# Will this change to a Trainium2 kernel pass its check?

The kernel runs 3 model parts in a row (gptneo, yuan, nllbd) on the 8 cores of one Trainium2 chip. It is written with Tile and Bass and kept as a source tree under src/, which a build step joins into one file. The check builds it, runs it in the instruction-level simulator with the race detector on, and compares the outputs with a reference. The source before the change passes.

## The change

~~~diff
--- a/src/common/exchange.py
+++ b/src/common/exchange.py
@@ -12,18 +12,17 @@
 def scatter(core, out, parts, arrived, sent):
     slot = core.slot
     core.cc.remote_dma_broadcast_einops(out, parts, remote_sem=slot[arrived], local_sem=slot[sent], rearrange="R p S f -> S p R f")
-def to_first(core, sends):
+def to_first(core, out, own, ready, value, name, settle=()):
     pool, sem = core.nc.gpsimd, core.sem
+    pool.wait_ge(sem[ready], value)
     for arm in pool.switch_core_id():
         rank = arm.logical % 8
         first = logical_to_physical_core_id(arm.logical - rank, arm.node_id_4)
         to, mask = CoreAddress.from_physical(first), get_dma_mask_from_physical(int(arm) % 128, first)
-        for out, own, ready, value, arrived, left in sends:
-            pool.wait_ge(sem[ready], value)
-            if rank:
-                pool.remote_dma(out[:, rank], own, sem[arrived], sem[left], to.pnc, to.rid, mask)
-            else:
-                pool.tensor_copy(out[:, 0], own)
-        for out, own, ready, value, arrived, left in sends:
-            pool.wait_ge(sem[left if rank else arrived], mask.bit_count() if rank else FIRST_ARRIVED)
+        if rank:
+            pool.remote_dma(out[:, rank], own, sem[name + "_first"], sem[name + "_left"], to.pnc, to.rid, mask)
+        else:
+            pool.tensor_copy(out[:, 0], own)
+        for n in settle:
+            pool.wait_ge(sem[n + ("_left" if rank else "_first")], mask.bit_count() if rank else FIRST_ARRIVED)
 
--- a/src/nllbd/norm.py
+++ b/src/nllbd/norm.py
@@ -18,6 +18,8 @@
     dve.bn_stats(pay.bitcast(F32)[:, 64:70], x).then_inc(sem["n_pay"], 1)
     pool.wait_ge(sem["n_paye"], i + 1)
     pool.wait_ge(sem["n_pay"], i + 1)
+    if i == 1:
+        pool.wait_ge(sem["n_clear"], 2)
     gather(core, mem["n_got"].bitcast(F32), pay.bitcast(F32), f"n_pay_{SITES[i]}", "sent")
 def project(core, i):
     nc, mem, sem = core.nc, core.mem, core.sem
--- a/src/nllbd/plan.py
+++ b/src/nllbd/plan.py
@@ -3,7 +3,7 @@
 from src.yuan.plan import NEXT, SOURCES
 SEMS = ["n_rows", "n_rowe", "n_mem", "n_meme", "n_pay", "n_payt", "n_paye", "n_payc", "n_stat", "n_u", "n_post"]
 SEMS += ["n_flip", "n_flipe", "n_sc", "n_max", "n_exp", "n_prob", "n_pt", "n_pte", "n_ptv", "n_mix", "n_mixe", "n_x", "n_xc", "n_xs"]
-SEMS += ["n_ht", "n_hida", "n_hidv", "n_dn", "n_dna", "n_dnv", "n_y2", "n_y2e", "n_y1_left", "n_y2_left"]
+SEMS += ["n_ht", "n_hida", "n_hidv", "n_dn", "n_dna", "n_dnv", "n_y2", "n_y2e", "n_clear", "n_y1_left", "n_y2_left"]
 SLOTS = [f"n_pay_{s}" for s in SITES] + ["n_mix_a", "n_mix_c", "n_parts"]
 REMOTE = ["n_y1_first", "n_y2_first"]
 MEM, W_CK, W_CV = (SOURCES + i for i in range(3))
--- a/src/nllbd/reduce.py
+++ b/src/nllbd/reduce.py
@@ -15,13 +15,11 @@
     products.add(core, acc, [mem["n_parts"][:, r, :] for r in range(8)], stop=True).then_inc(sem["n_y2"], 1)
     dve.wait_ge(sem["n_y2"], 1)
     dve.tensor_copy(mem["n_y2_own"], acc).then_inc(sem["n_y2e"], 1)
-    y1 = (mem["y1"], mem["y1_own"], "y_y1", 2, "n_y1_first", "n_y1_left")
-    y2 = (mem["y2"], mem["n_y2_own"], "n_y2e", 1, "n_y2_first", "n_y2_left")
-    to_first(core, [y1, y2])
+    to_first(core, mem["y2"], mem["n_y2_own"], "n_y2e", 1, "n_y2", settle=("n_y1", "n_y2"))
     pool.wait_ge(sem["sent"], 144)
 def clear(core):
     pool, mem, sem = core.nc.gpsimd, core.mem, core.sem
     pool.wait_ge(sem["y_out"], 1)
     for name in ("y1", "y2"):
-        pool.memset(mem[name].bitcast(F32), 0.0)
+        pool.memset(mem[name].bitcast(F32), 0.0).then_inc(sem["n_clear"], 1)
 
--- a/src/schedule.py
+++ b/src/schedule.py
@@ -74,6 +74,7 @@
     stream.issue(core, core.nc.scalar, nllbd.late(core, "c"), nllbd.W_CO)
     sources.values(core)
     norms.project(core, 1)
+    output.send(core)
     queries.run(core, 1)
     attend.run(core, 1)
     prepare.row(core, 2, 0)
--- a/src/yuan/output.py
+++ b/src/yuan/output.py
@@ -1,6 +1,6 @@
 import concourse.bass as bass
 from src.common import products
-from src.common.exchange import ARRIVED
+from src.common.exchange import ARRIVED, to_first
 from src.common.stream import RING, RING_NAMES
 from src.yuan.plan import W_O
 def residual(core, pid):
@@ -23,4 +23,6 @@
     products.chain(core, acc, [(mix[:, k // 2, k % 2, :], w[:, k, :]) for k in range(16)], start=False).then_inc(sem["y_out"], 1)
     dve.wait_ge(sem["y_out"], c + 1)
     dve.tensor_copy(mem["y1_own"][:, 128 * c : 128 * c + 128], acc).then_inc(sem["y_y1"], 1)
+def send(core):
+    to_first(core, core.mem["y1"], core.mem["y1_own"], "y_y1", 2, "n_y1")
 
~~~

## Review

The diff moves the y1 send into output.send, called from src/schedule.py after norms.project(core, 1), and adds the semaphore n_clear. What stands before and after that call on the Pool engine, and where is reduce.clear called?

~~~text
$ cat -n src/schedule.py | sed -n '1,80p'
1	from src.common import consts, exchange, stream, vectors, warm
2	from src.gptneo import down, norm, reduce, up
3	from src.gptneo import plan as gptneo
4	from src.nllbd import attend, ffn, prepare, queries, residual, sources
5	from src.nllbd import norm as norms
6	from src.nllbd import plan as nllbd
7	from src.nllbd import reduce as total
8	from src.yuan import keys, output, project, rotary, scores, softmax, values
9	from src.yuan import plan as yuan
10	SEMS = consts.NAMES + stream.RING_NAMES + vectors.NAMES + gptneo.SEMS + yuan.SEMS + nllbd.SEMS
11	REMOTE = nllbd.REMOTE
12	SLOTS = exchange.SLOTS + gptneo.SLOTS + yuan.SLOTS + nllbd.SLOTS
13	def run(core):
14	    gptneo.load_input(core)
15	    vectors.load(core)
16	    mem, sync = core.mem, core.nc.sync
17	    stream.issue(core, sync, gptneo.stream(core), gptneo.UP)
18	    stream.issue(core, sync, yuan.stream(core, sync.partition_id(), nllbd.sources(core), nllbd.projections(core)), gptneo.END)
19	    consts.build(core)
20	    norm.run(core)
21	    pid = core.nc.gpsimd.partition_id()
22	    gptneo.own_input(core, pid)
23	    vectors.own_gains(core, pid)
24	    consts.build_late(core)
25	    up.run(core)
26	    vectors.spread_turns(core)
27	    down.run(core)
28	    reduce.send_parts(core)
29	    keys.transpose(core, range(0, 8))
30	    reduce.run(core)
31	    output.residual(core, pid)
32	    keys.transpose(core, range(8, 16))
33	    warm.run(core, 16, "y_sc0", mem["y_k0"][:, 0, :])
34	    project.run(core)
35	    rotary.turn(core)
36	    rotary.flip(core)
37	    for n in range(16, 32):
38	        scores.cached(core, 0, [2 * n - 32, 2 * n - 31])
39	        keys.transpose(core, [n])
40	    scores.new(core)
41	    rotary.expand(core, 1)
42	    softmax.run(core, 0)
43	    scores.cached(core, 1, range(16))
44	    softmax.new_value(core, 0)
45	    sources.flip(core)
46	    scores.cached(core, 1, range(16, 32))
47	    sources.keys(core)
48	    values.run(core, 0, range(2))
49	    softmax.run(core, 1)
50	    values.close(core, 0)
51	    softmax.new_value(core, 1)
52	    values.run(core, 1, range(3))
53	    values.close(core, 1)
54	    values.send(core)
55	    prepare.row(core, 0, 0)
56	    warm.run(core, 3, "warm", core.mem["y_v1"][:, 0, :])
57	    output.run(core, 0)
58	    norms.send(core, 0, core.mem["y1_own"][:, 0:128], core.mem["y1_own"][:, 0:128])
59	def decode(core):
60	    mem = core.mem
61	    w = mem["n_w_qkv"].rearrange("p r n -> p (r n)")[:, 0:512]
62	    stream.issue(core, core.nc.scalar, nllbd.late(core, "a"), nllbd.W_O)
63	    prepare.row(core, 0, 1)
64	    norms.project(core, 0)
65	    total.clear(core)
66	    queries.run(core, 0)
67	    attend.run(core, 0)
68	    prepare.row(core, 1, 0)
69	    prepare.row(core, 1, 1)
70	    output.run(core, 1)
71	    residual.add(core, 0)
72	    norms.send(core, 1, mem["n_x"], mem["n_x_bf"])
73	    residual.keep(core, 0)
74	    stream.issue(core, core.nc.scalar, nllbd.late(core, "c"), nllbd.W_CO)
75	    sources.values(core)
76	    norms.project(core, 1)
77	    queries.run(core, 1)
78	    attend.run(core, 1)
79	    prepare.row(core, 2, 0)
80	    warm.run(core, 1, "warm", w)
~~~

Lines 65, 72 and 76 of src/schedule.py show clear before norms.send(core, 1), and the new y1 send would follow norms.project(core, 1). The other side is the payload exchange itself, from the norm.py hunk. Does project hold Pool until the payloads of all cores have arrived?

~~~text
$ cat -n src/nllbd/norm.py | sed -n '1,75p'
1	from src.common import products
2	from src.common.exchange import ARRIVED, gather
3	from src.common.norm import aggregate
4	from src.common.types import ACT, ALU, F32
5	from src.nllbd.config import BEFORE, COL, EPS, PIECES, POSTS, SITES, US, WIDTH
6	def send(core, i, x, x_bf):
7	    nc, mem, sem = core.nc, core.mem, core.sem
8	    pe, act, dve, pool = nc.tensor, nc.scalar, nc.vector, nc.gpsimd
9	    pay = mem["n_pay"]
10	    for eng in (pe, dve):
11	        eng.wait_ge(*((sem["y_y1"], 1) if i == 0 else (sem["n_xc"], 2 * i - (eng is pe))))
12	    for eng in (act, dve):
13	        eng.wait_ge(sem["sent"], 16 * BEFORE[i])
14	    pe.transpose(mem["n_payp"], x_bf, mem["ident"]).then_inc(sem["n_payt"], 1)
15	    act.wait_ge(sem["gown"], 1)
16	    act.wait_ge(sem["n_payt"], i + 1)
17	    act.activation(pay[:, 0:128], mem["n_payp"], ACT.Copy, scale=mem["gown"][:, i : i + 1]).then_inc(sem["n_paye"], 1)
18	    dve.bn_stats(pay.bitcast(F32)[:, 64:70], x).then_inc(sem["n_pay"], 1)
19	    pool.wait_ge(sem["n_paye"], i + 1)
20	    pool.wait_ge(sem["n_pay"], i + 1)
21	    gather(core, mem["n_got"].bitcast(F32), pay.bitcast(F32), f"n_pay_{SITES[i]}", "sent")
22	def project(core, i):
23	    nc, mem, sem = core.nc, core.mem, core.sem
24	    pe, dve = nc.tensor, nc.vector
25	    site = SITES[i]
26	    got, small, u, z = mem["n_got"], mem["small"], (mem["n_u0"], mem["n_u1"]), mem["n_z"]
27	    w, rows = mem[("n_w_qkv", "n_w_cq", "n_w_up")[i]], mem["n_rows"][:, :, COL[site] : COL[site] + WIDTH[site]]
28	    dve.wait_ge(sem[f"n_pay_{site}"], ARRIVED)
29	    aggregate(core, got.bitcast(F32)[:, :, 64:70], small[:, 16:18], EPS, small[:, 18:20], "n_stat", 3 * i)
30	    pe.wait_ge(sem[f"n_pay_{site}"], ARRIVED)
31	    dve.wait_ge(sem["n_rowe"], 2 * i + 2)
32	    for j, (a, b) in enumerate(PIECES[i]):
33	        at = POSTS[i] + 2 * j
34	        products.chain(core, u[j][:, : b - a], [(got[:, r, 0:128], w[:, r, a:b]) for r in range(8)]).then_inc(sem["n_u"], 1)
35	        dve.wait_ge(sem["n_u"], US[i] + j + 1)
36	        dve.scalar_tensor_tensor(z[:, a:b], rows[:, 0, a:b], small[:, 16:17], u[j][:, : b - a], ALU.mult, ALU.subtract, reverse1=True).then_inc(sem["n_post"], 1)
37	        dve.wait_ge(sem["n_post"], at + 1)
38	        dve.wait_ge(sem["n_stat"], 3 * i + 3)
39	        dve.scalar_tensor_tensor(mem["n_out"][:, a:b], z[:, a:b], small[:, 19:20], rows[:, 1, a:b], ALU.mult, ALU.add).then_inc(sem["n_post"], 1)
~~~

The payload waits at src/nllbd/norm.py:28 and 30 are on dve and pe; what aggregate, called at line 29, puts on Pool is not printed yet. Hazards: a remote y1 write reaching the first core before its clear, a y1_own read meeting a later write, and shared counts. In attend, the next call after clear and queries in src/schedule.py, which exchange is waited on and by which engine?

~~~text
$ cat -n src/nllbd/attend.py | sed -n '1,80p'
1	from src.common.exchange import gather
2	from src.common.softmax import exponentials, shares
3	from src.common.types import FREE
4	from src.nllbd.config import BLOCKS
5	def run(core, i):
6	    nc, mem, sem = core.nc, core.mem, core.sem
7	    pe, act, dve, pool = nc.tensor, nc.scalar, nc.vector, nc.gpsimd
8	    n, kT, small = 128 * BLOCKS[i], mem[("n_kT", "n_ckT")[i]], mem["small"]
9	    value = (lambda c: mem["n_out"][:, 256:384]) if i == 0 else (lambda c: mem["n_cv"][:, c, :])
10	    pe.wait_ge(sem["n_flipe"], (2, 3)[i])
11	    if i == 1:
12	        pe.wait_ge(sem["n_meme"], 5)
13	    for h in range(2):
14	        hs = slice(64 * h, 64 * h + 64)
15	        pe.matmul(mem[f"n_sc{h}"][:, :n], mem["n_qT"][hs, :], kT[hs, :], start=i == 1, stop=True).then_inc(sem["n_sc"], 1)
16	    for h in range(2):
17	        dve.wait_ge(sem["n_sc"], 2 * i + h + 1)
18	        dve.reduce_max(small[:, 32 + h : 33 + h], mem[f"n_sc{h}"][:, :n], FREE, negate=True).then_inc(sem["n_max"], 1)
19	    for h in range(2):
20	        act.wait_ge(sem["n_max"], 2 * i + h + 1)
21	        exponentials(core, mem["n_p"][:, h, :n], mem[f"n_sc{h}"][:, :n], small[:, 32 + h : 33 + h], 1.0, small[:, 34 + h : 35 + h]).then_inc(sem["n_exp"], 1)
22	    for h in range(2):
23	        dve.wait_ge(sem["n_exp"], 2 * i + h + 1)
24	        part = (mem["n_pb"][:, h, :n], mem["n_p"][:, h, :n])
25	        shares(core, [part], small[:, 34 + h : 35 + h], small[:, 36 + h : 37 + h], "n_prob", 4 * i + 2 * h)
26	        pe.wait_ge(sem["n_prob"], 4 * i + 2 * h + 2)
27	        for c in range(BLOCKS[i]):
28	            x = pe.transpose(mem[f"n_pt{h}"][:, c, :], mem["n_pb"][:, h, 128 * c : 128 * c + 128], mem["ident"])
29	        x.then_inc(sem["n_pt"], 1)
30	    act.wait_ge(sem["n_pt"], 2 * i + 1)
31	    act.copy(mem["n_pT"][:, 0, : BLOCKS[i], :], mem["n_pt0"][:, : BLOCKS[i], :]).then_inc(sem["n_pte"], 1)
32	    dve.wait_ge(sem["n_pt"], 2 * i + 2)
33	    dve.tensor_copy(mem["n_pT"][:, 1, : BLOCKS[i], :], mem["n_pt1"][:, : BLOCKS[i], :]).then_inc(sem["n_ptv"], 1)
34	    pe.wait_ge(sem["n_post"], (4, 6)[i])
35	    for h in range(2):
36	        hs = slice(64 * h, 64 * h + 64)
37	        pe.wait_ge(sem[("n_pte", "n_ptv")[h]], i + 1)
38	        for c in range(BLOCKS[i]):
39	            x = pe.matmul(mem["n_mx"][hs, :], value(c)[:, hs], mem["n_pT"][:, h, c, :], start=c == 0, stop=c == BLOCKS[i] - 1)
40	    x.then_inc(sem["n_mix"], 1)
41	    act.wait_ge(sem["n_mix"], i + 1)
42	    if i == 1:
43	        act.wait_ge(sem["sent"], 96)
44	    act.copy(mem["n_mix_own"], mem["n_mx"]).then_inc(sem["n_mixe"], 1)
45	    pool.wait_ge(sem["n_mixe"], i + 1)
46	    gather(core, mem["n_mixes"], mem["n_mix_own"], ("n_mix_a", "n_mix_c")[i], "sent")
~~~

Pool order must be found elsewhere. From the diff's names: where are y1, y1_own, y2, n_y2_own and the semaphores y_y1, y_out, n_y1_first and n_y1_left placed, written, read, raised and waited on?

~~~text
$ grep -rnE 'y1|y2|y_out|n_clear' src
src/main.py:29:        nc.sync.dma_start(half, mem["y1"][:, :, 128 * c : 128 * c + 128])
src/main.py:30:    nc.scalar.dma_start(outs[2][:, :], mem["y2"].rearrange("p r f -> p (r f)"))
src/nllbd/norm.py:11:        eng.wait_ge(*((sem["y_y1"], 1) if i == 0 else (sem["n_xc"], 2 * i - (eng is pe))))
src/nllbd/reduce.py:15:    products.add(core, acc, [mem["n_parts"][:, r, :] for r in range(8)], stop=True).then_inc(sem["n_y2"], 1)
src/nllbd/reduce.py:16:    dve.wait_ge(sem["n_y2"], 1)
src/nllbd/reduce.py:17:    dve.tensor_copy(mem["n_y2_own"], acc).then_inc(sem["n_y2e"], 1)
src/nllbd/reduce.py:18:    y1 = (mem["y1"], mem["y1_own"], "y_y1", 2, "n_y1_first", "n_y1_left")
src/nllbd/reduce.py:19:    y2 = (mem["y2"], mem["n_y2_own"], "n_y2e", 1, "n_y2_first", "n_y2_left")
src/nllbd/reduce.py:20:    to_first(core, [y1, y2])
src/nllbd/reduce.py:24:    pool.wait_ge(sem["y_out"], 1)
src/nllbd/reduce.py:25:    for name in ("y1", "y2"):
src/nllbd/plan.py:6:SEMS += ["n_ht", "n_hida", "n_hidv", "n_dn", "n_dna", "n_dnv", "n_y2", "n_y2e", "n_y1_left", "n_y2_left"]
src/nllbd/plan.py:8:REMOTE = ["n_y1_first", "n_y2_first"]
src/nllbd/residual.py:14:    products.add(core, acc, [mem["y1_own"][:, 0:128]] if i == 0 else [mem["n_x_bf"], mem["n_x_lo"]])
src/schedule.py:58:    norms.send(core, 0, core.mem["y1_own"][:, 0:128], core.mem["y1_own"][:, 0:128])
src/common/arena.py:60:    "y2": (R1 + 27 * KB, (8, 128), BF),
src/common/arena.py:65:    "n_y2_own": (R1 + 31 * KB, (128,), BF),
src/common/arena.py:75:    "y1": (R8 + 26 * KB, (8, 256), BF),
src/common/arena.py:79:    "y1_own": (R8 + 37 * KB, (256,), BF),
src/common/arena.py:109:    **{f"y_y1{c}": ((2, 5)[c], (128,), F32) for c in range(2)},
src/yuan/output.py:15:    acc, mix, w = mem[f"y_y1{c}"], mem["y_mix"], mem[f"y_w_o{c}"]
src/yuan/output.py:23:    products.chain(core, acc, [(mix[:, k // 2, k % 2, :], w[:, k, :]) for k in range(16)], start=False).then_inc(sem["y_out"], 1)
src/yuan/output.py:24:    dve.wait_ge(sem["y_out"], c + 1)
src/yuan/output.py:25:    dve.tensor_copy(mem["y1_own"][:, 128 * c : 128 * c + 128], acc).then_inc(sem["y_y1"], 1)
src/yuan/plan.py:4:SEMS += ["y_qx", "y_soft", "y_exp", "y_dg", "y_pv", "y_pn", "y_mx", "y_mix", "y_out", "y_y1", "y_res"]
~~~

The grep put y1 and y1_own at src/common/arena.py:75 and 79, y2 and n_y2_own at 60 and 65, the output accumulators at 109. In attend, arrival of the n_mix_a slot is not waited on in the lines read. Which other tensors share the bytes of y1 and y1_own?

~~~text
$ cat -n src/common/arena.py | sed -n '1,80p'
1	from src.common.types import BF, F32
2	KB = 1024
3	R1, R2, R3, R4, R5, R6, R7, R8 = (k * KB for k in (0, 32, 64, 88, 120, 152, 160, 162))
4	TOP = 204 * KB
5	REGIONS = {
6	    "g_w_up": (R1, (16, 1024), BF),
7	    "g_w_down": (R2, (8, 2048), BF),
8	    "y_k0": (R4, (32, 512), BF),
9	    "y_w_qkv": (R3, (16, 3, 256), BF),
10	    "y_k1": (R1, (32, 512), BF),
11	    "y_v0": (R2, (32, 512), BF),
12	    "y_v1": (R5, (32, 512), BF),
13	    "y_w_o0": (R8 + 26 * KB, (16, 128), BF),
14	    "y_w_o1": (R3, (16, 128), BF),
15	    "n_w_qkv": (R3 + 8 * KB, (8, 384), BF),
16	    **{f"n_w_{n}": (R3 + k * KB, (8, 128), BF) for n, k in (("o", 14), ("ck", 16), ("cv", 18), ("cq", 20), ("co", 22))},
17	    "n_w_up": (R4, (8, 512), BF),
18	    "n_w_down": (R4 + 8 * KB, (4, 1024), BF),
19	    "n_memT": (R4 + 22 * KB, (8, 3, 128), BF),
20	    "y_qx": (R6, (32, 128), BF),
21	    "y_px": (R7, (2, 32, 4, 4), BF),
22	}
23	GPTNEO = {
24	    "g_x": (R8, (2048,), BF),
25	    "g_xn": (R8 + 4 * KB, (2048,), BF),
26	    "g_hT": (R8 + 8 * KB, (16, 128), BF),
27	    "g_hidT": (R8 + 12 * KB, (8, 128), BF),
28	    "g_part": (R8 + 14 * KB, (8, 256), BF),
29	    "g_got": (R8 + 18 * KB, (8, 256), BF),
30	}
31	YUAN = {
32	    "y_y0T": (R8, (16, 128), BF),
33	    "y_t1": (R8 + 4 * KB, (4, 2, 64), F32),
34	    "y_t2": (R8 + 6 * KB, (4, 2, 64), F32),
35	    "y_qkv": (R8 + 8 * KB, (6, 128), BF),
36	    "y_qm": (R8 + 9 * KB + 512, (2, 128), BF),
37	    "y_km": (R8 + 10 * KB, (2, 128), BF),
38	    "y_vT": (R8 + 10 * KB + 512, (2, 128), BF),
39	    "y_diag": (R8 + 11 * KB, (128,), BF),
40	    "y_pv": (R8 + 14 * KB, (2, 128), F32),
41	    "y_s": (R8 + 12 * KB, (132,), F32),
42	    "y_p": (R8 + 12 * KB + 544, (132,), F32),
43	    "y_pb": (R8 + 13 * KB + 128, (128,), BF),
44	    "y_pt": (R8 + 13 * KB + 384, (4, 32), BF),
45	    "y_sq": (R8 + 14 * KB, (2048,), BF),
46	    "y_mix": (R8 + 18 * KB, (8, 2, 128), BF),
47	}
48	NLLBD = {
49	    "n_mem": (R8, (3, 1024), BF),
50	    "n_rows": (R1, (2, 1024), F32),
51	    "n_z": (R1 + 8 * KB, (512,), F32),
52	    "n_out": (R1 + 10 * KB, (512,), BF),
53	    "n_got": (R1 + 11 * KB, (8, 140), BF),
54	    "n_mixes": (R1 + 14 * KB, (8, 128), BF),
55	    "n_p": (R1 + 16 * KB, (2, 384), BF),
56	    "n_pb": (R1 + 19 * KB, (2, 384), BF),
57	    "n_pT": (R1 + 21 * KB, (2, 3, 128), BF),
58	    "n_part": (R1 + 23 * KB, (8, 128), BF),
59	    "n_parts": (R1 + 25 * KB, (8, 128), BF),
60	    "y2": (R1 + 27 * KB, (8, 128), BF),
61	    "n_hidT": (R1 + 29 * KB, (4, 128), BF),
62	    "n_x": (R1 + 30 * KB, (128,), F32),
63	    "n_x_bf": (R1 + 30 * KB + 512, (128,), BF),
64	    "n_x_lo": (R1 + 30 * KB + 768, (128,), BF),
65	    "n_y2_own": (R1 + 31 * KB, (128,), BF),
66	    "n_qT": (R1 + 31 * KB + 256, (128,), BF),
67	    "n_kT": (R1 + 31 * KB + 512, (128,), BF),
68	    "n_mix_own": (R1 + 31 * KB + 768, (128,), BF),
69	    "n_pay": (R4 + 28 * KB, (140,), BF),
70	    "n_ckT": (R4 + 29 * KB, (384,), BF),
71	    "n_cv": (R4 + 30 * KB, (3, 128), BF),
72	}
73	KEPT = {
74	    "y0": (R8 + 22 * KB, (8, 256), BF),
75	    "y1": (R8 + 26 * KB, (8, 256), BF),
76	    "brow": (R8 + 30 * KB, (3072,), BF),
77	    "y0_own": (R8 + 36 * KB, (256,), BF),
78	    "y_mix_own": (R8 + 36 * KB + 512, (2, 128), BF),
79	    "y1_own": (R8 + 37 * KB, (256,), BF),
80	    "y0_res": (R8 + 37 * KB + 512, (2, 128), BF),
~~~

Arena lines 13 and 75 put y1 on the bytes of y_w_o0; y1_own at line 79 has its own 512 bytes. The diff changes exchange.to_first. How do gather, scatter and to_first issue their transfers, and which counts do ARRIVED and FIRST_ARRIVED hold?

~~~text
$ cat -n src/common/exchange.py | sed -n '1,40p'
1	from concourse.libnrt import CoreAddress
2	from concourse.replica_groups import get_dma_mask_from_physical, logical_to_physical_core_id
3	SLOTS = ["sent"]
4	ARRIVED = 16
5	LANDING = ["g_got", "y0", "y_mix", "n_got", "n_mixes", "n_parts"]
6	FIRST_ARRIVED = 3 * 16 + 4 * 8
7	def opened(core, slots):
8	    return core.tc.collective(replica_groups=[list(range(8))], sems=len(slots), shared_outs=[core.mem[n] for n in LANDING])
9	def gather(core, out, own, arrived, sent):
10	    slot = core.slot
11	    core.cc.remote_dma_broadcast_einops(out, own, remote_sem=slot[arrived], local_sem=slot[sent], repeat="R p f -> S p R f")
12	def scatter(core, out, parts, arrived, sent):
13	    slot = core.slot
14	    core.cc.remote_dma_broadcast_einops(out, parts, remote_sem=slot[arrived], local_sem=slot[sent], rearrange="R p S f -> S p R f")
15	def to_first(core, sends):
16	    pool, sem = core.nc.gpsimd, core.sem
17	    for arm in pool.switch_core_id():
18	        rank = arm.logical % 8
19	        first = logical_to_physical_core_id(arm.logical - rank, arm.node_id_4)
20	        to, mask = CoreAddress.from_physical(first), get_dma_mask_from_physical(int(arm) % 128, first)
21	        for out, own, ready, value, arrived, left in sends:
22	            pool.wait_ge(sem[ready], value)
23	            if rank:
24	                pool.remote_dma(out[:, rank], own, sem[arrived], sem[left], to.pnc, to.rid, mask)
25	            else:
26	                pool.tensor_copy(out[:, 0], own)
27	        for out, own, ready, value, arrived, left in sends:
28	            pool.wait_ge(sem[left if rank else arrived], mask.bit_count() if rank else FIRST_ARRIVED)
~~~

The grep named src/main.py:29 and 30 as the readers of y1 and y2. How does main order those output transfers after the remote arrivals?

~~~text
$ cat -n src/main.py | sed -n '1,80p'
1	from concourse.mybir import EngineType
2	from src import schedule
3	from src.common import exchange
4	from src.common.core import Core
5	ALL = ("core_a", "core_b", "hbm")
6	def input_shard_spec():
7	    cols, rows, vec = (None, ALL), (ALL, None), (ALL,)
8	    spec = {"gptneo_w_up": cols, "gptneo_b_up": vec, "gptneo_b_down": vec, "gptneo_w_down": rows}
9	    spec |= {f"yuan_w_{n}": cols for n in "qkv"}
10	    spec |= {f"yuan_{n}_past": (None, ALL, None, None) for n in "kv"}
11	    for n in ("q", "k", "v", "o", "cq", "ck", "cv", "co", "up", "down"):
12	        spec[f"nllbd_w_{n}"] = rows if n == "down" else cols
13	        spec[f"nllbd_b_{n}"] = vec
14	    return spec
15	def tile_stack_gptneo_yuan_nllbd_kernel(tc, ins, outs):
16	    nc = tc.nc
17	    core = Core(tc, ins, schedule.SEMS, schedule.REMOTE)
18	    mem = core.mem
19	    with exchange.opened(core, schedule.SLOTS) as cc:
20	        core.open(cc, schedule.SLOTS)
21	        with tc.tile_critical(name="layers"):
22	            schedule.run(core)
23	        with tc.tile_critical(name="decode", sync_engine=EngineType.Pool):
24	            schedule.decode(core)
25	        tc.no_sync_barrier()
26	    nc.sync.dma_start(outs[0][:, :], mem["y0"].rearrange("p r f -> p (r f)"))
27	    for c in range(2):
28	        half = outs[1][:, 1024 * c : 1024 * c + 1024].rearrange("p (r f) -> p r f", r=8)
29	        nc.sync.dma_start(half, mem["y1"][:, :, 128 * c : 128 * c + 128])
30	    nc.scalar.dma_start(outs[2][:, :], mem["y2"].rearrange("p r f -> p (r f)"))
~~~

The grep named src/nllbd/residual.py:14 as the reader of y1_own in residual.add, which feeds norms.send(core, 1). Does residual.add wait for the n_mix_a arrival from the other cores before it raises n_xc, thereby tying a rank's y1 send to what the first core issued on Pool?

~~~text
$ cat -n src/nllbd/residual.py | sed -n '1,50p'
1	from src.common import products
2	from src.common.exchange import ARRIVED
3	from src.common.stream import RING, RING_NAMES
4	from src.common.types import ALU
5	from src.common.vectors import WIDTHS, first
6	from src.nllbd.plan import W_CO, W_O
7	def add(core, i):
8	    nc, mem, sem = core.nc, core.mem, core.sem
9	    pe, act, dve = nc.tensor, nc.scalar, nc.vector
10	    acc, load, at = mem["n_y"], (W_O, W_CO)[i], first(WIDTHS, ("nllbd_b_o", "nllbd_b_co")[i])
11	    pe.wait_ge(sem["n_xc"], 2 * i)
12	    products.row(core, acc, mem["brow"][0:1, at : at + 128])
13	    pe.wait_ge(sem["n_x"], i)
14	    products.add(core, acc, [mem["y1_own"][:, 0:128]] if i == 0 else [mem["n_x_bf"], mem["n_x_lo"]])
15	    pe.wait_ge(sem[RING_NAMES[load % RING]], 16 * (load // RING + 1))
16	    pe.wait_ge(sem[("n_mix_a", "n_mix_c")[i]], ARRIVED)
17	    w = mem[("n_w_o", "n_w_co")[i]]
18	    products.chain(core, acc, [(mem["n_mixes"][:, r, :], w[:, r, :]) for r in range(8)], start=False).then_inc(sem["n_xs"], 1)
19	    act.wait_ge(sem["n_xs"], i + 1)
20	    act.copy(mem["n_x_bf"], acc).then_inc(sem["n_xc"], 1)
21	    dve.wait_ge(sem["n_xc"], 2 * i + 1)
22	    dve.tensor_copy(mem["n_x"], acc).then_inc(sem["n_xc"], 1)
23	def keep(core, i):
24	    dve, mem, sem = core.nc.vector, core.mem, core.sem
25	    dve.wait_ge(sem["n_xc"], 2 * i + 2)
26	    dve.tensor_tensor(mem["n_x_lo"], mem["n_x"], mem["n_x_bf"], ALU.subtract).then_inc(sem["n_x"], 1)
~~~

Residual.py:16 waits for n_mix_a ARRIVED before n_xs, n_xc and so a rank's y1 send; the first core issues its n_mix_a gather on Pool after the memsets, with no n_clear wait there. Main.py:25 showed only a barrier call. Does Pool order alone place a finished memset before a later transfer's remote signal for the race detector?

~~~text
$ grep -rnE '[Rr]ace detect|in program order|program order|same engine|pipelin|happens.before|vector clock' docs
(library or docs, not printed)
~~~

The grep pointed to docs/trainium-docs/engines/04-gpsimd-engine.md:145, which speaks of an unwaited Pool pair being reported by the race detector; no line so far shows Pool order covering a transfer. Which Pool pairs does that page say need a semaphore wait, and does it cover a memset followed by a transfer?

~~~text
$ cat -n docs/trainium-docs/engines/04-gpsimd-engine.md | sed -n '105,165p'
(library or docs, not printed)
~~~

For raw Bass, page 04-gpsimd-engine.md says that a Pool instruction may start before the one ahead of it is complete, while whatever waits on that one's semaphore is held until then. Its case is a Pool instruction reading partitions that another Q7 core wrote in the preceding one, and it says that the simulator reports such a pair when the wait is missing. A memset followed by a transfer is not named there. Which Pool instructions and waits in src could complete the memsets, or follow them, before the n_mix_a gather?

~~~text
$ grep -rnE 'pool\.|gpsimd|drain|barrier|gather\(|scatter\(' src
src/main.py:25:        tc.no_sync_barrier()
src/gptneo/reduce.py:5:    sem, pool = core.sem, core.nc.gpsimd
src/gptneo/reduce.py:6:    pool.wait_ge(sem["g_pa"], 2)
src/gptneo/reduce.py:7:    pool.wait_ge(sem["g_pv"], 2)
src/gptneo/reduce.py:8:    scatter(core, core.mem["g_got"], core.mem["g_part"], "g_parts", "sent")
src/gptneo/reduce.py:11:    pe, dve, pool = nc.tensor, nc.vector, nc.gpsimd
src/gptneo/reduce.py:20:    pool.wait_ge(sem["g_y0"], 1)
src/gptneo/reduce.py:21:    gather(core, mem["y0"], mem["y0_own"], "g_y0_all", "sent")
src/gptneo/plan.py:15:    pool, mem, sem = core.nc.gpsimd, core.mem, core.sem
src/gptneo/plan.py:16:    pool.wait_ge(sem["g_in"], 16)
src/gptneo/plan.py:17:    pool.tensor_copy(mem["x_own"], mem["g_x"][:, bass.ds(pid * 256, 256)]).then_inc(sem["g_own"], 1)
src/nllbd/norm.py:8:    pe, act, dve, pool = nc.tensor, nc.scalar, nc.vector, nc.gpsimd
src/nllbd/norm.py:19:    pool.wait_ge(sem["n_paye"], i + 1)
src/nllbd/norm.py:20:    pool.wait_ge(sem["n_pay"], i + 1)
src/nllbd/norm.py:21:    gather(core, mem["n_got"].bitcast(F32), pay.bitcast(F32), f"n_pay_{SITES[i]}", "sent")
src/nllbd/reduce.py:7:    pe, dve, pool = nc.tensor, nc.vector, nc.gpsimd
src/nllbd/reduce.py:21:    pool.wait_ge(sem["sent"], 144)
src/nllbd/reduce.py:23:    pool, mem, sem = core.nc.gpsimd, core.mem, core.sem
src/nllbd/reduce.py:24:    pool.wait_ge(sem["y_out"], 1)
src/nllbd/reduce.py:26:        pool.memset(mem[name].bitcast(F32), 0.0)
src/nllbd/ffn.py:7:    pe, act, dve, pool = nc.tensor, nc.scalar, nc.vector, nc.gpsimd
src/nllbd/ffn.py:30:    pool.wait_ge(sem["n_dna"], 1)
src/nllbd/ffn.py:31:    pool.wait_ge(sem["n_dnv"], 1)
src/nllbd/ffn.py:32:    scatter(core, mem["n_parts"], mem["n_part"], "n_parts", "sent")
src/nllbd/attend.py:7:    pe, act, dve, pool = nc.tensor, nc.scalar, nc.vector, nc.gpsimd
src/nllbd/attend.py:45:    pool.wait_ge(sem["n_mixe"], i + 1)
src/nllbd/attend.py:46:    gather(core, mem["n_mixes"], mem["n_mix_own"], ("n_mix_a", "n_mix_c")[i], "sent")
src/schedule.py:21:    pid = core.nc.gpsimd.partition_id()
src/common/norm.py:3:    dve, pool, s = core.nc.vector, core.nc.gpsimd, core.sem[sem]
src/common/norm.py:6:    pool.wait_ge(s, at + 1)
src/common/norm.py:7:    pool.tensor_tensor(out[:, 1:2], out[:, 0:1], core.mem["half"], ALU.pow).then_inc(s, 1)
src/common/consts.py:4:    pool, mem, sem = core.nc.gpsimd, core.mem, core.sem["const"]
src/common/consts.py:6:    pool.memset(mem["half"], -0.5).then_inc(sem, 1)
src/common/consts.py:7:    pool.memset(mem["ones"], 1.0)
src/common/consts.py:8:    pool.memset(ident, 0.0).then_inc(sem, 1)
src/common/consts.py:9:    pool.wait_ge(sem, 2)
src/common/consts.py:10:    pool.affine_select(out=ident, in_=ident, compare_op=ALU.not_equal, fill=1.0, base=0, pattern=[[-1, 128]], channel_multiplier=1).then_inc(sem, 1)
src/common/consts.py:14:    pool, mem, sem = core.nc.gpsimd, core.mem, core.sem
src/common/consts.py:15:    pool.memset(mem["y_px"], 0.0)
src/common/consts.py:16:    pool.memset(mem["y_qx"], 0.0).then_inc(sem["zeros"], 1)
(59 lines in all)
~~~

The grep showed no drain; its Pool lines between clear and a later send include src/common/norm.py:6 and 7, and norms.project calls aggregate after dve's payload wait. So project may hold Pool through aggregate. Which engine raises n_stat to at + 1 ahead of Pool's wait, and after what?

~~~text
$ cat -n src/common/norm.py | sed -n '1,25p'
1	from src.common.types import ALU
2	def root(core, value, scale, eps, out, sem, at):
3	    dve, pool, s = core.nc.vector, core.nc.gpsimd, core.sem[sem]
4	    dve.wait_ge(s, at)
5	    dve.tensor_scalar(out[:, 0:1], value, scale, eps, ALU.mult, ALU.add).then_inc(s, 1)
6	    pool.wait_ge(s, at + 1)
7	    pool.tensor_tensor(out[:, 1:2], out[:, 0:1], core.mem["half"], ALU.pow).then_inc(s, 1)
8	def aggregate(core, stats, mv, eps, out, sem, at):
9	    dve, s = core.nc.vector, core.sem[sem]
10	    dve.wait_ge(s, at)
11	    dve.bn_aggr(mv, stats).then_inc(s, 1)
12	    root(core, mv[:, 1:2], 1.0, eps, out, sem, at + 1)
13	def row_stats(core, x, width, stats, sem):
14	    for c in range(width // 512):
15	        i = core.nc.vector.bn_stats(stats[:, 6 * c : 6 * c + 6], x[:, c * 512 : (c + 1) * 512])
16	    i.then_inc(core.sem[sem], 1)
~~~

The engine dve raises n_stat to 4 and 5 after the cross payload wait, and Pool waits for 5 before pow. The y1 send thus follows arrival of every payload, each sent after n_clear 2. The library's handling of a transfer between collectives stays open. Does the check pass?

## Verdict

1. The change sends y1 after norms.project(core, 1) instead of in the final reduce, and makes the Pool gather of norms.send(core, 1) wait for n_clear 2.
2. Main hazard: on the first core y1 (src/common/arena.py:75) lies on y_w_o0 (13) and is zeroed by clear. Its memsets follow y_out 1. They raise n_clear twice, and the payload gather waits for both.
3. The receiving side holds. src/nllbd/norm.py:28 makes dve wait for ARRIVED. With at = 3, aggregate raises n_stat to 4, root to 5, and Pool waits for 5 (src/common/norm.py:4-6). A rank's Pool therefore sends y1 only after the payload arrival, which includes the first core's payload, sent after its finished memsets.
4. The first core's own tensor_copy follows its n_clear wait.
5. y1_own is complete at y_y1 2, raised in output.run, and has its own 512 bytes; output.run(1) precedes the send, so no cycle is seen.
6. Counts: y1 and y2 keep separate first and left semaphores. settle waits for both pairs with the old values, so the final guard remains.
7. Open: how the library handles remote_dma and switch_core_id between collectives, semaphore capacity for n_clear, and how the critical section's end covers the earlier tensor_copy. These weigh less; the likely outcome is a pass.

Forecast: passes.

## The check

~~~text
tile_stack_gptneo_yuan_nllbd.py: 40 modules, 1142 lines
Relative error of output 0 in the simulator: 2.730e-03
Relative error of output 1 in the simulator: 3.998e-03
Relative error of output 2 in the simulator: 6.328e-03
1 passed
~~~

## What the pass rests on

The check passed on all 8 cores, with relative errors 2.730e-03, 3.998e-03 and 6.328e-03. That does not show which order carries the safety. With the n_clear wait in src/nllbd/norm.py taken away and all else kept, does the detector report the y1 memset against a remote y1 write?

In src/nllbd/norm.py the wait for n_clear 2 makes the first core's memsets of y1 and y2 finish before its cross payload leaves. Other ranks' Pool engines wait, through n_stat 5, for that payload before sending y1. Without the wait, nothing read shows the memset's completion before the payload's signal, so a remote write into y1 is likely unordered with the memset: a data race on the first core.

~~~diff
--- a/src/nllbd/norm.py
+++ b/src/nllbd/norm.py
@@ -18,8 +18,6 @@
     dve.bn_stats(pay.bitcast(F32)[:, 64:70], x).then_inc(sem["n_pay"], 1)
     pool.wait_ge(sem["n_paye"], i + 1)
     pool.wait_ge(sem["n_pay"], i + 1)
-    if i == 1:
-        pool.wait_ge(sem["n_clear"], 2)
     gather(core, mem["n_got"].bitcast(F32), pay.bitcast(F32), f"n_pay_{SITES[i]}", "sent")
 def project(core, i):
     nc, mem, sem = core.nc, core.mem, core.sem
~~~

Data race: the race detector likely raises RaceCondition between the Pool memset of y1 on the first core and a remote write of y1 by another rank.

~~~text
tile_stack_gptneo_yuan_nllbd.py: 40 modules, 1140 lines
E   concourse.bass_interp.WorkerRaceCondition: Worker process crashed during simulation: 1 (exit code 1)
E   Worker 1 raised bass_rust.RaceCondition: Single-core race (core 0)
E   WRITE(timed_kernel/y1_1654) without proper synchronization with prior op WRITE(timed_kernel/y1_1654) which is Pool instruction #23, but this WRITE is only synchronized with Pool instructions through #22.
E   Prior Instruction I-1655 :  PL Memset wait:S[y_out]>=1 out=[dt.float32@timed_kernel/y1_1654_set:[[1024, 128], [1, 1024]]] mode=Const constant=0  update:S[n_clear]++1 layer=timed_kernel
E   Current Instruction I-1872 :  PL TensorCopy out=[dt.bfloat16@timed_kernel/y1_1654_set:[[2048, 128], [1, 256]]] in=[dt.bfloat16@timed_kernel/y1_own_1574_set:[[256, 128], [1, 256]]]  layer=timed_kernel
E   Prior WRITE AP: PhysicalAccessPattern(ap=[[1024, 128], [1, 1024]], offset=0, dtype=dt.float32, dynamic_ap_info=None, memref='timed_kernel/y1_1654', memsetref='timed_kernel/y1_1654_set', shape_register=None, bass_ap=None)
E   Current WRITE AP: PhysicalAccessPattern(ap=[[2048, 128], [1, 256]], offset=0, dtype=dt.bfloat16, dynamic_ap_info=None, memref='timed_kernel/y1_1654', memsetref='timed_kernel/y1_1654_set', shape_register=None, bass_ap=None)
E   Shadow view of prior WRITE:1570
E   Shadow view of current WRITE:1667
E   Prior Instruction Traceback:
E     File "test_sim_stack_gptneo_yuan_nllbd.py", line 1161, in test_tile_stack_gptneo_yuan_nllbd
E       _rtest()
E     File "test_sim_stack_gptneo_yuan_nllbd.py", line 867, in test_tile_stack_gptneo_yuan_nllbd
E       _ret = tile_stack_gptneo_yuan_nllbd_kernel(tc, ins, outs)
E     File "src/main.py:24, in tile_stack_gptneo_yuan_nllbd_kernel
E       schedule__decode(core)
E     File "src/schedule.py:65, in schedule__decode
E       nllbd_reduce__clear(core)
E     File "src/nllbd/reduce.py:24, in nllbd_reduce__clear
E       pool.memset(mem[name].bitcast(common_types__F32), 0.0).then_inc(sem["n_clear"], 1)
E   Current Instruction Traceback:
E     File "test_sim_stack_gptneo_yuan_nllbd.py", line 1161, in test_tile_stack_gptneo_yuan_nllbd
E       _rtest()
E     File "test_sim_stack_gptneo_yuan_nllbd.py", line 867, in test_tile_stack_gptneo_yuan_nllbd
E       _ret = tile_stack_gptneo_yuan_nllbd_kernel(tc, ins, outs)
E     File "src/main.py:24, in tile_stack_gptneo_yuan_nllbd_kernel
E       schedule__decode(core)
E     File "src/schedule.py:77, in schedule__decode
E       yuan_output__send(core)
E     File "src/yuan/output.py:27, in yuan_output__send
E       common_exchange__to_first(core, core.mem["y1"], core.mem["y1_own"], "y_y1", 2, "n_y1")
E     File "src/common/exchange.py:25, in common_exchange__to_first
E       pool.tensor_copy(out[:, 0], own)
E   caused by RuntimeError: in instruction I-1872: OpDebugInfo(OpDebugInfoData { op_name: None, tensorizer_id: None, filename: Some("tile_stack_gptneo_yuan_nllbd.py"), lineno: Some(218), bass_funcname: Some("common_exchange__to_first"), kernel_name: Some("test_tile_stack_gptneo_yuan_nllbd:timed_kernel"), 
1 failed
~~~

## Why

In the changed kernel both memsets in clear (src/nllbd/reduce.py) raise n_clear, and Pool waits for n_clear 2 in src/nllbd/norm.py before the cross payload gather and the early y1 send. With that wait the check passed. With it removed, the race detector raised RaceCondition on core 0: the y1 memset against the TensorCopy of y1_own into y1 from to_first, both on Pool. The runs do not isolate whether the wait also guards the remote y1 writes.

The try forecast a data race rightly, but named a remote write; the reported pair was local.

The early y1 send held with the n_clear wait ahead of it and failed when that wait alone was removed, while the source before the change, sending y1 in the final reduce, passed without n_clear.

Read before the verdict: src/schedule.py:1-80, src/nllbd/norm.py:1-75, src/nllbd/attend.py:1-80, src/common/arena.py:1-80, src/common/exchange.py:1-40, src/main.py:1-80, src/nllbd/residual.py:1-50, docs/trainium-docs/engines/04-gpsimd-engine.md:105-165, src/common/norm.py:1-25.
